# Will this change to a Trainium2 kernel pass its check?

The kernel runs 3 model parts in a row (jina, sd15, granite350) on the 8 cores of one Trainium2 chip. It is written with Tile and Bass and kept as a source tree under src/, which a build step joins into one file. The check builds it, runs it in the instruction-level simulator with the race detector on, and compares the outputs with a reference. The source before the change passes.

## The change

~~~diff
--- a/src/common/consts.py
+++ b/src/common/consts.py
@@ -29,7 +29,7 @@
             k.pool.then(nc.gpsimd.tensor_tensor(out=out, in0=out, in1=k.ident[:size, n * i : n * i + n], op=ALU.add))
     odd = k.stack4.rearrange("p (i w) -> p w i", w=2)[:, 1]
     k.consts_in = k.pool.mark(nc.gpsimd.tensor_copy(out=k.odd4, in_=odd))
-def vectors(k, names, row):
+def vectors(k, names, row, lane=None):
     ticks, first = [], row
     for name, n, width in names:
         src = k.ins[name][:]
@@ -37,7 +37,7 @@
         k.col[name] = row
         for a, b, r in ((0, full * width, full), (full * width, n, 1 if rest else 0)):
             if r:
-                ticks.append(k.stream.load(k.flat[row : row + r, : (b - a) // r], src[a:b].rearrange("(r c) -> r c", r=r), (k.flat_clear,)))
+                ticks.append(k.stream.load(k.flat[row : row + r, : (b - a) // r], src[a:b].rearrange("(r c) -> r c", r=r), (k.flat_clear,), lane))
                 row += r
     return first, row, ticks
 def turn_vectors(k, loaded):
--- a/src/common/stream.py
+++ b/src/common/stream.py
@@ -4,22 +4,23 @@
         self.k, self.n = k, 0
         self.sems = [k.tc.alloc_semaphore(f"load_{i}") for i in range(DEPTH)]
         self.count = [0] * DEPTH
-    def _turn(self, after):
+    def _turn(self, lane, after):
         i = self.n % DEPTH
         self.n += 1
-        self.k.sp.wait(*after)
+        lane.wait(*after)
         if self.count[i]:
-            self.k.sp.wait((self.sems[i], self.count[i]))
+            lane.wait((self.sems[i], self.count[i]))
         self.count[i] += 16
         return self.sems[i], self.count[i]
     def hold(self, *ticks):
         self.k.sp.wait(*ticks)
-    def load(self, out, in_, after=()):
-        sem, n = self._turn(after)
-        self.k.nc.sync.dma_start(out=out, in_=in_).then_inc(sem, 16)
+    def load(self, out, in_, after=(), lane=None):
+        lane = lane or self.k.sp
+        sem, n = self._turn(lane, after)
+        lane.eng.dma_start(out=out, in_=in_).then_inc(sem, 16)
         return sem, n
     def load_by_rank(self, out, source, after=()):
-        sem, n = self._turn(after)
+        sem, n = self._turn(self.k.sp, after)
         for arm in self.k.nc.sync.switch_core_id(n=128):
             self.k.nc.sync.dma_start(out=out, in_=source(arm.logical % 8)).then_inc(sem, 16)
         return sem, n
--- a/src/granite/ffn.py
+++ b/src/granite/ffn.py
@@ -25,10 +25,10 @@
     ticks = [k.dve.mark(nc.vector.scalar_tensor_tensor(out=g.ghn[:, lo:hi], in0=g.gx2[:, lo:hi], scalar=st.ap[:N, 15:16], in1=g.gg_m[:, lo:hi],
                                                        op0=ALU.mult, op1=ALU.mult)) for lo, hi in HALVES]
     st.free = (ticks[-1],)
-    k.pool.wait(ticks[-1])
-    g.x2_in = k.pool.mark(nc.gpsimd.tensor_scalar(out=g.gx2, in0=g.gx2, scalar1=0.25, scalar2=None, op0=ALU.mult))
     yield
     g.h2_in = turned_halves(k, g.ghn, lambda b: g.gh2T[:, 4 * b : 4 * b + 4, :], [(t,) for t in ticks], KT, N)[1]
+    k.act.wait(ticks[-1])
+    g.x2_in = k.act.mark(nc.scalar.activation(out=g.gx2, in_=g.gx2, func=ACTF.Copy, scale=0.25))
     yield
 def up(k, b):
     nc, g = k.nc, k.g
--- a/src/granite/loads.py
+++ b/src/granite/loads.py
@@ -1,12 +1,11 @@
 from src.common.base import rows
 from src.granite.config import E, G
-def caches(k, after):
+def cache(k, n, after):
     g, st = k.g, k.stream
-    g.in_ = {}
-    for n in ("k", "v"):
-        src = k.ins[f"granite350_{n}_past"][:, 0].rearrange("(i w) (p s) e -> s w p i e", s=2, w=2)
-        g.in_[n] = [st.load(getattr(g, f"g{n}c")[:, :, s, E * w : E * w + E], src[s, w], after=after) for s in range(2) for w in range(2)]
-    g.in_["cs"] = [st.load(g.gcs[:, i, :], k.ins[f"granite350_{n}"][0, :].partition_broadcast(64), after=after) for i, n in enumerate(("cos", "sin"))]
+    src = k.ins[f"granite350_{n}_past"][:, 0].rearrange("(i w) (p s) e -> s w p i e", s=2, w=2)
+    g.in_[n] = [st.load(getattr(g, f"g{n}c")[:, :, s, E * w : E * w + E], src[s, w], after=after) for s in range(2) for w in range(2)]
+def turns(k, after):
+    k.g.in_["cs"] = [k.stream.load(k.g.gcs[:, i, :], k.ins[f"granite350_{n}"][0, :].partition_broadcast(64), after=after) for i, n in enumerate(("cos", "sin"))]
 def projections(k, after):
     g, st = k.g, k.stream
     g.in_["qkv"] = [st.load(g.gwqkv[:, :, a:b], rows(k.ins[f"granite350_w_{n}"]), after=after) for n, a, b in (("q", 0, 256), ("k", 256, 320), ("v", 320, 384))]
--- a/src/granite/plan.py
+++ b/src/granite/plan.py
@@ -3,9 +3,9 @@
 from src.granite.config import D, E, FM, G, KT, N, PAIRS, S, X
 PLAN = (
     ("keep", "gx", [N, X], BF), ("keep", "grm", [128, KT, N], BF), ("keep", "grs", [N, D], BF),
-    ("gcache", "gkc", [128, PAIRS, 2, 2 * E], BF), ("gcache", "gvc", [128, PAIRS, 2, 2 * E], BF), ("gcache", "gcs", [N, 2, 32], BF),
+    ("gcache", "gkc", [128, PAIRS, 2, 2 * E], BF), ("gturn", "gvc", [128, PAIRS, 2, 2 * E], BF), ("gcache", "gcs", [N, 2, 32], BF),
     ("gcache", "grot", [N, 2, 2, 32], F32),
-    ("gturn", "gkT", [128, PAIRS, S + 2], BF),
+    ("gcache", "gkT", [128, PAIRS, S + 2], BF),
     ("gqkv", "gwqkv", [128, KT, 384], BF), ("gqkv", "gqb", [128, 2, 16, 128], BF),
     ("gact", "gxn", [N, X], BF), ("gact", "gxT", [128, 5, N], BF), ("gcache", "gt1", [N, 5, 2, 32], F32), ("gcache", "gt2", [N, 5, 2, 32], F32),
     ("gact", "gqd", [N, 5, 2, E], BF), ("gact", "gvn", [N, E], BF), ("gact", "gvx", [128, 2, 128], BF), ("gact", "gst", [128, 2, 8], F32),
@@ -17,6 +17,7 @@
 )
 def rings(k):
     g = k.g
+    g.in_ = {}
     g.st, g.p, g.act = (Ring(g, n, split(2)) for n in ("gst", "gp", "gact"))
     g.weights_in = [None] * 2
 
--- a/src/jina/loads.py
+++ b/src/jina/loads.py
@@ -17,17 +17,16 @@
     order = np.array(order, np.float32).reshape(2, 1, T)
     table = k.nc.inline_tensor(order, name="jina_order")
     query = k.nc.inline_tensor(np.ascontiguousarray(-order[:, 0, :OWN].reshape(2, 3, 128).transpose(0, 2, 1)), name="jina_query")
+    k.first_vectors = vectors(k, FIRST, 0, k.act)
     for half, out, weights in ((0, j.jx, "vk"), (1, j.jx_other, "q")):
         for a, n in ((0, 1), (1, 2)):
             j.x_in += [st.load_by_rank(out[:, a : a + n, :], x_rows(k, half, a, n))] * n
-            if half == 0:
-                take(weights[a])
+        for w in weights:
+            take(w)
         if half == 0:
-            k.first_vectors = vectors(k, FIRST, 0)
             j.posk_row = st.load_by_rank(quadrants(j.jposk), lambda me: table[me % 2, 0, :].partition_broadcast(4), (k.rows_clear,))
             j.posq_in = st.load_by_rank(j.jposq, lambda me: query[me % 2])
             j.slope_row = st.load(j.jslope[:, 0:3], ins["jina_slope"][:].partition_broadcast(128))
-    take("q")
 def small(k):
     j, st = k.j, k.stream
     for n in ("g_a", "b_a"):
--- a/src/schedule.py
+++ b/src/schedule.py
@@ -20,33 +20,31 @@
     loads.small(k)
     k.vectors = consts.vectors(k, jconfig.VECTORS + sconfig.VECTORS + gconfig.VECTORS, 64)
     loads.later(k)
-    consts.warm(k, 8)
+    consts.warm(k, 9)
 def project(k):
     j = k.j
     qkv.tile(k, 0)
-    consts.warm(k, 10)
-    for t in (1, 2):
-        qkv.tile(k, t)
-        qkv.values(k, t - 1)
+    consts.warm(k, 14)
+    qkv.tile(k, 1)
+    qkv.tile(k, 2)
+    consts.warm(k, 6)
+    qkv.values(k, 0)
     consts.turn_vectors(k, k.first_vectors)
     qkv.prepare(k)
+    qkv.values(k, 1)
     attend.positions(k)
+    qkv.values(k, 2)
     qkv.keys(k, 0)
-    gaps = [attend.gaps(k, 0)]
+    qkv.tile(k, 3)
+    gaps = [attend.gaps(k, t) for t in range(3)]
     j.made = [attend.bias(k, gaps[0], hd) for hd in range(3)]
-    for t in (3, 4, 5):
+    for t in (4, 5):
         qkv.tile(k, t)
         qkv.values(k, t - 1)
     qkv.keys(k, 1)
     qkv.queries(k, 0, 128)
     heads = iter([(t, hd) for hd in range(3) for t in (1, 2)])
     j.ahead = lambda n: j.made.extend(attend.bias(k, gaps[t], hd) for t, hd in [next(heads) for _ in range(n)])
-    def filler():
-        qkv.values(k, 5)
-        qkv.queries(k, 128, 384)
-        consts.turn_vectors(k, k.vectors)
-        gaps.extend(attend.gaps(k, t) for t in (1, 2))
-    return filler
 def last(k):
     return tuple((lane.sem, lane.n) for lane in (k.pe, k.act, k.dve, k.pool))
 def others(k):
@@ -76,19 +74,20 @@
             keys.turned(k, i, k.dve if i % 2 else k.act, after)
         k.arena.use(k, "main")
     return go
-def jina(k, filler):
+def jina(k):
     j, s, port, f = k.j, k.s, k.port, hands(k)
-    steps(attend.first_tile(k, filler), None, None, None, lambda: j.ahead(3))
+    steps(attend.first_tile(k, lambda: qkv.values(k, 5)), None, None, None, lambda: j.ahead(3), None, None, f("0:3"), None, None, f("0:3"))
+    qkv.queries(k, 128, 384)
+    consts.turn_vectors(k, k.vectors)
     k.arena.use(k, "main")
     k.stream.hold(port["jm0"].here())
     loads.last(k)
     s.w_in = {}
     sloads.take(k, ("g_a", "b_a", "wk", "wq", "wv", "wo"))
+    f("4:10")()
+    j.ga_in, j.ba_in = (consts.spread_row(k, getattr(j, f"j{n}"), j.w_in[n]) for n in ("g_a", "b_a"))
     f("4:8")()
-    j.ga_in, j.ba_in = (consts.spread_row(k, getattr(j, f"j{n}"), j.w_in[n]) for n in ("g_a", "b_a"))
-    f("4:5")()
-    steps(proj.tile(k, 0), None, None, None, f("4:3"), None, f("0:2"))
-    k.nc.scalar.preload_act_table_set(GELU)
+    steps(proj.tile(k, 0), None, None, None, lambda: (k.nc.scalar.preload_act_table_set(GELU), f("4:4")()), None, f("0:3"))
     steps(ffn.up(k, (0,)))
     k.nc.scalar.preload_act_table_set(EXP)
     f("1:0")()
@@ -96,14 +95,14 @@
     steps(ffn.down(k, 0))
     j.gm_in, j.bm_in = (consts.spread_row(k, getattr(j, f"j{n}"), j.w_in[n]) for n in ("g_m", "b_m"))
     sloads.spread(k, "g_a", "b_a")
-    f("3:6 3:5 3:6")()
-    steps(finish.tiles(k, (0,), j.jy0), f("2:4"), None, None, f("0:6"))
-    steps(first.normed(k, j.y_in), f("0:6"))
+    f("3:8 3:8 3:10")()
+    steps(finish.tiles(k, (0,), j.jy0), f("2:8"), None, None, f("0:8"))
+    steps(first.normed(k, j.y_in), f("0:10"))
     k.stream.hold(port["js0"].here())
     sloads.take(k, ("mem", "wck", "wcv"), (j.q_in, j.k_in, j.v_in))
     sloads.take(k, ("g_c", "b_c"))
     sloads.biases(k)
-    f("4:6 4:4 4:4 2:4")()
+    f("4:8 4:8 4:8 2:6")()
 def sd15(k):
     j, s, port, f = k.j, k.s, k.port, hands(k)
     turned = first.turned(k, port["sh"].here())
@@ -111,40 +110,44 @@
     k.stream.hold(port["sh"].here())
     sloads.take(k, ("wcq", "wco", "g_m", "b_m", "wgate"))
     sloads.spread(k, "g_c", "b_c")
-    f("0:4")()
+    f("0:5")()
     kT = sattend.keys(k, (*turned, s.w_in["wk"]))
     qT = sattend.queries(k, s.swq, (*turned, s.w_in["wq"]))
     v = sattend.values(k, (*turned, s.w_in["wv"]))
-    f("0:2")()
-    steps(sattend.attend(k, port["srm"], s.skT, lambda r: s.sv[:, r, :], 256, (kT, qT, v), s.smix, s.srm), f("0:14"))
+    f("0:3")()
+    steps(sattend.attend(k, port["srm"], s.skT, lambda r: s.sv[:, r, :], 256, (kT, qT, v), s.smix, s.srm), f("0:18"))
     send(k, port["y0"], ONE, finish.moves_rows(k, (0,), j.jy0), senders=8)
     sattend.memory(k)
     k.back.until(38)
     attended = last(k)
-    f("2:6 2:4")()
+    f("2:8 2:10")()
     k.stream.hold(port["srm"].here())
+    gloads.cache(k, "k", attended + tuple(port[p].gone() for p in ("jm0", "jm1", "jm2")))
     sloads.take(k, ("wup", "wdown"))
-    gloads.caches(k, attended + tuple(port[p].gone() for p in ("jm0", "jm1", "jm2")))
+    gloads.turns(k, attended)
     sloads.spread(k, "g_m", "b_m")
     steps(output.output(k, port["srm"], s.srm, s.swo, "sd15_b_o", s.sx, (s.sg_c, [s.gc_in]), (s.sb_c, [s.bc_in]), (port["sx"].here(), s.w_in["wo"], s.w_in["b_o"])),
-          f("0:8"), f("1:6 1:0"), f("0:3"))
+          f("0:10"), f("1:8 1:0"), f("0:3"))
     qT = sattend.queries(k, s.swcq, (*s.hT_in, s.w_in["wcq"]))
-    f("0:3")()
-    steps(sattend.attend(k, port["src"], s.skTm, lambda r: s.svm, 128, (qT, s.mem_in), s.smixc, s.src), f("0:8"), f("1:0"))
-    f("2:8 2:8")()
+    f("0:4")()
+    steps(sattend.attend(k, port["src"], s.skTm, lambda r: s.svm, 128, (qT, s.mem_in), s.smixc, s.src), f("0:12"), f("1:0"))
+    f("2:4")()
+    turn(k, attended, 0, 1, 2, 3)()
+    f("2:10")()
     k.stream.hold(port["src"].here())
     steps(output.output(k, port["src"], s.src, s.swco, "sd15_b_co", s.sx2, (s.sg_m, [s.gm_in]), (s.sb_m, [s.bm_in]), (s.x2_in, s.w_in["wco"], s.w_in["b_co"])),
-          f("0:8"), f("1:6 1:0"), f("0:3"))
-    turning = last(k)
-    k.nc.scalar.preload_act_table_set(GELU)
+          f("0:10"), lambda: (k.nc.scalar.preload_act_table_set(GELU), f("1:8 1:0")()), f("0:3"))
+    crossed = last(k)
     steps(sffn.up(k))
+    turn(k, attended, 4, 5)()
     sffn.down(k)
+    gloads.cache(k, "v", crossed)
     f("1:0")()
     projected = last(k)
     gloads.projections(k, projected)
     keys.clear_queries(k, projected)
     keys.rotation(k)
-    f("3:0")()
+    f("3:4")()
     k.stream.hold(port["srs"].here())
     gloads.output(k, last(k))
     odd, rows = sffn.total(k, port["srs"].here())
@@ -153,27 +156,28 @@
     keys.gain(k)
     f("4:0")()
     k.nc.scalar.preload_act_table_set(EXP)
-    turn(k, turning, 0, 1, 2, 3)()
-    j.up_over = last(k)
+    turn(k, attended, 6, 7)()
+    over = last(k)
     for n in ("gate", "up"):
-        gloads.ffn(k, n, j.up_over)
+        gloads.ffn(k, n, over)
 def granite(k):
     j, port, f = k.j, k.port, hands(k)
-    steps(gqkv.project(k, port["gx"].here()), turn(k, (), 4, 5), turn(k, (), 6, 7))
-    steps(gqkv.rotate(k), f("2:0"))
+    steps(gqkv.project(k, port["gx"].here()), f("0:8"), f("0:4"))
+    steps(gqkv.rotate(k), f("0:6"), f("0:2"))
     gqkv.new_values(k)
     got = [gattend.scores(k, t) for t in range(2)]
-    steps(gattend.weights(k, 0, *got[0]), f("2:0"))
-    steps(gattend.weights(k, 1, *got[1]), f("2:0"))
+    steps(gattend.weights(k, 0, *got[0]))
+    steps(gattend.weights(k, 1, *got[1]), f("0:4"))
     gattend.mixing(k)
-    gloads.ffn(k, "down", last(k) + tuple(port[p].gone() for p in ("js1", "js2")))
-    f("5:8")()
-    steps(gffn.output(k, port["grm"].here(), (j.y_in,)), f("0:8"), f("0:6"), f("0:4"))
-def end(k):
-    port, f = k.port, hands(k)
+    f("6:4")()
+    over = last(k)
+    gloads.ffn(k, "down", over + tuple(port[p].gone() for p in ("js1", "js2")))
+    steps(gffn.output(k, port["grm"].here(), over), f("0:10"), f("0:8"), f("0:4"))
     hidden = [gffn.up(k, b) for b in range(2)]
     send(k, port["grs"], HALF, gffn.moves(k), (gffn.down(k, hidden),))
-    f("0:20")()
+    f("5:10")()
+def end(k):
+    port = k.port
     send(k, port["y2"], ONE, gffn.moves_rows(k), gffn.total(k, port["grs"].here()), senders=8)
     exchange.settle(k)
 def run(tc, ins, outs):
@@ -195,7 +199,8 @@
         k.back = Background(k, others(k))
         with section(k, "jina"):
             start(k)
-            jina(k, project(k))
+            project(k)
+            jina(k)
         with section(k, "sd15"):
             sd15(k)
         with section(k, "granite"):
~~~

## Review

This read asks what the head of src/schedule.py holds before the change.

~~~text
$ cat -n src/schedule.py | sed -n '1,80p'
1	from contextlib import ExitStack
2	from src.common import consts, exchange
3	from src.common.arena import Arena
4	from src.common.background import Background, steps, weave
5	from src.common.base import BF, Kit
6	from src.common.exchange import ALL, HALF, ONE, send
7	from src.common.section import deliver, lanes, section
8	from src.common.stream import Stream
9	from src.granite import attend as gattend, config as gconfig, ffn as gffn, keys, loads as gloads, plan as gplan, qkv as gqkv
10	from src.jina import attend, config as jconfig, ffn, finish, loads, plan as jplan, proj, qkv
11	from src.sd15 import attend as sattend, config as sconfig, ffn as sffn, first, loads as sloads, output, plan as splan
12	PORTS = "jm0 jm1 jm2 js0 js1 js2 y0 sh sx srm src srs y1 gx grm grs y2".split()
13	EXP, GELU = "natural_log_exp_and_others", "gelu_apprx_tanh_and_others"
14	def start(k):
15	    j, s = k.j, k.s
16	    k.nc.scalar.preload_act_table_set(EXP)
17	    consts.build(k)
18	    consts.clear_rows(k, j.jposk, j.jg_a, j.jb_a, j.jg_m, j.jb_m, s.sg_a, s.sb_a, s.sg_c, s.sb_c, s.sg_m, s.sb_m)
19	    loads.early(k)
20	    loads.small(k)
21	    k.vectors = consts.vectors(k, jconfig.VECTORS + sconfig.VECTORS + gconfig.VECTORS, 64)
22	    loads.later(k)
23	    consts.warm(k, 8)
24	def project(k):
25	    j = k.j
26	    qkv.tile(k, 0)
27	    consts.warm(k, 10)
28	    for t in (1, 2):
29	        qkv.tile(k, t)
30	        qkv.values(k, t - 1)
31	    consts.turn_vectors(k, k.first_vectors)
32	    qkv.prepare(k)
33	    attend.positions(k)
34	    qkv.keys(k, 0)
35	    gaps = [attend.gaps(k, 0)]
36	    j.made = [attend.bias(k, gaps[0], hd) for hd in range(3)]
37	    for t in (3, 4, 5):
38	        qkv.tile(k, t)
39	        qkv.values(k, t - 1)
40	    qkv.keys(k, 1)
41	    qkv.queries(k, 0, 128)
42	    heads = iter([(t, hd) for hd in range(3) for t in (1, 2)])
43	    j.ahead = lambda n: j.made.extend(attend.bias(k, gaps[t], hd) for t, hd in [next(heads) for _ in range(n)])
44	    def filler():
45	        qkv.values(k, 5)
46	        qkv.queries(k, 128, 384)
47	        consts.turn_vectors(k, k.vectors)
48	        gaps.extend(attend.gaps(k, t) for t in (1, 2))
49	    return filler
50	def last(k):
51	    return tuple((lane.sem, lane.n) for lane in (k.pe, k.act, k.dve, k.pool))
52	def others(k):
53	    j = k.j
54	    yield from weave(2, *(attend.tile(k, t, lambda: j.made.pop(0)) for t in (1, 2)))
55	    yield from proj.tile_apart(k, 1)
56	    yield from proj.tile_apart(k, 2)
57	    yield from ffn.up(k, (1, 2))
58	    yield from ffn.down(k, 1)
59	    yield from ffn.down(k, 2)
60	    yield from finish.tiles(k, (1, 2), j.jy12)
61	    send(k, k.port["y0"], ONE, finish.moves_rows(k, (1, 2), j.jy12), (j.y_in,), senders=8)
62	    yield
63	def hands(k):
64	    def f(plan):
65	        def go():
66	            for n, m in (p.split(":") for p in plan.split()):
67	                k.back.fill(int(n))
68	                if int(m):
69	                    consts.warm(k, int(m))
70	        return go
71	    return f
72	def turn(k, after, *which):
73	    def go():
74	        k.arena.use(k, "back")
75	        for i in which:
76	            keys.turned(k, i, k.dve if i % 2 else k.act, after)
77	        k.arena.use(k, "main")
78	    return go
79	def jina(k, filler):
80	    j, s, port, f = k.j, k.s, k.port, hands(k)
~~~

The listing holds start, project, the background generator others, which hands advances in pieces, and the head of jina. This read asks how the memory plan of granite places gkc, gvc, gkT and gcs before the change.

~~~text
$ cat -n src/granite/plan.py | sed -n '1,40p'
1	from src.common.base import BF, F32
2	from src.common.order import Ring, split
3	from src.granite.config import D, E, FM, G, KT, N, PAIRS, S, X
4	PLAN = (
5	    ("keep", "gx", [N, X], BF), ("keep", "grm", [128, KT, N], BF), ("keep", "grs", [N, D], BF),
6	    ("gcache", "gkc", [128, PAIRS, 2, 2 * E], BF), ("gcache", "gvc", [128, PAIRS, 2, 2 * E], BF), ("gcache", "gcs", [N, 2, 32], BF),
7	    ("gcache", "grot", [N, 2, 2, 32], F32),
8	    ("gturn", "gkT", [128, PAIRS, S + 2], BF),
9	    ("gqkv", "gwqkv", [128, KT, 384], BF), ("gqkv", "gqb", [128, 2, 16, 128], BF),
10	    ("gact", "gxn", [N, X], BF), ("gact", "gxT", [128, 5, N], BF), ("gcache", "gt1", [N, 5, 2, 32], F32), ("gcache", "gt2", [N, 5, 2, 32], F32),
11	    ("gact", "gqd", [N, 5, 2, E], BF), ("gact", "gvn", [N, E], BF), ("gact", "gvx", [128, 2, 128], BF), ("gact", "gst", [128, 2, 8], F32),
12	    ("gact", "gp", [128, 2, S + 2], BF), ("gact", "gpT", [128, 2, 2, 128], BF), ("gact", "gdn", [128, 2, 128], BF), ("gact", "gmix", [128, 2, N], BF),
13	    ("gout", "gwo", [128, KT, D], BF), ("gout", "gg_m", [N, D], BF), ("gffn", "gwgate", [128, KT, 128 * FM], BF), ("gffn", "gwup", [128, KT, 128 * FM], BF),
14	    ("gffn", "ghn", [N, D], BF), ("gffn", "gwdown", [128, FM, D], BF), ("gffn", "gx2", [N, D], F32),
15	    ("gffn", "gh2T", [128, KT, N], BF), ("gffn", "gpart", [N, D], BF),
16	    ("gact", "gact", [128, 2, 128], F32), ("gact", "ghid", [128, FM, N], BF), ("gffn", "gy", [16, D], BF),
17	)
18	def rings(k):
19	    g = k.g
20	    g.st, g.p, g.act = (Ring(g, n, split(2)) for n in ("gst", "gp", "gact"))
21	    g.weights_in = [None] * 2
~~~

gkc and gvc stand in group gcache and gkT in gturn before the change, so the swap changes two groups. This read asks which other regions overlap gcache and gturn and how tiles are placed inside a region.

~~~text
$ cat -n src/common/arena.py | sed -n '1,53p'
1	from contextlib import ExitStack
2	from concourse import mybir
3	from src.common.base import BF, F32, Space
4	from src.common.order import Ring
5	ZONES = {
6	    "keep": (0, 28928),
7	    "att": (28928, 43200),
8	    "pro": (72128, 16896),
9	    "ffn": (89024, 54336),
10	    "short": (143360, 20736),
11	    "sd": (164096, 47104),
12	    "gcache": (28928, 43200), "gqkv": (72128, 16896), "gffn": (89024, 54336),
13	    "sact": (143360, 13824), "sfirst": (157184, 6912), "slate": (157184, 6912),
14	    "gturn": (164096, 16512), "gact": (180608, 11200), "gout": (191808, 19200),
15	}
16	SIZE = 212736
17	class Arena:
18	    def __init__(self, k, stack: ExitStack):
19	        self.nc, self.tensors, self.dram = k.nc, [], []
20	        self.base = -(-k.nc.sbuf_base // 32) * 32
21	        stack.enter_context(k.nc.sbuf_tensor("arena", [128, SIZE // 4], F32))
22	        self.used = {z: 0 for z in ZONES}
23	        self.psum = stack.enter_context(k.nc.psum_tensor("banks", [128, 8, 512], F32))
24	        k.tensors["psum"] = self.psum
25	    def place(self, space, zone, name, shape, dtype):
26	        first, size = ZONES[zone]
27	        at = self.used[zone]
28	        n = mybir.dt.size(dtype)
29	        for d in shape[1:]:
30	            n *= d
31	        self.used[zone] = at + -(-n // 32) * 32
32	        assert self.used[zone] <= size, f"zone {zone} is full at {name}: {self.used[zone]}"
33	        t = self.nc.alloc_sbuf_tensor_at(name, list(shape), dtype, offset=self.base + first + at)
34	        self.tensors.append(t)
35	        space.tensors[name] = t
36	    def fill(self, space, plan):
37	        for zone, name, shape, dtype in plan:
38	            self.place(space, zone, name, shape, dtype)
39	    def named(self):
40	        names, Space.named = Space.named, set()
41	        return [t[:] for t in [*self.tensors, self.psum, *self.dram] if t.name in names]
42	    def rows(self, k, i, shape):
43	        t = self.nc.dram_tensor(f"rows_{i}", list(shape), BF)
44	        self.dram.append(t)
45	        k.tensors[f"y{i}"] = t
46	    def banks(self, k):
47	        one = Ring(k, "psum", lambda p: [p[:, i, :] for i in range(4)])
48	        two = Ring(k, "psum", lambda p: [p[:, 4:6, :], p[:, 6:8, :]])
49	        low, high = one.part(0, 1), one.part(2, 3)
50	        self.sets = {"all": (low, high, two), "main": (high, high, two.part(0)), "back": (low, low, two.part(1))}
51	        self.use(k, "all")
52	    def use(self, k, name):
53	        k.tr, k.mm, k.acc = self.sets[name]
~~~

The region table lies in src/common/arena.py and granite's sizes depend on constants. This read asks for the values of PAIRS, S, E, N and KT in src/granite/config.py.

~~~text
$ cat -n src/granite/config.py | sed -n '1,16p'
1	B, D, G, E, S, F = 128, 1024, 4, 64, 256, 2048
2	EPS = 1e-6
3	SCALE = 0.0625
4	RES = 0.263
5	KT = D // 128
6	N = B // 2
7	PAIRS = N // 2
8	FM = F // 4 // 128
9	X = 640
10	_Q = ("core_a", "core_b")
11	SPEC = {
12	    "granite350_w_q": (None, _Q), "granite350_w_k": (None, _Q), "granite350_w_v": (None, _Q),
13	    "granite350_k_past": ("hbm", _Q, None, None), "granite350_v_past": ("hbm", _Q, None, None),
14	    "granite350_w_gate": (None, _Q), "granite350_w_up": (None, _Q), "granite350_w_down": (_Q, None),
15	}
16	VECTORS = [("granite350_g_a", 1024, 128)]
~~~

The imports of src/schedule.py show jina's plan as one more user of the regions. This read asks which jina tiles lie in the regions that gcache, gturn and gffn may overlap.

~~~text
$ cat -n src/jina/plan.py | sed -n '1,25p'
1	from src.common.base import BF, F32
2	from src.common.order import Ring, split
3	from src.jina.config import D, FM, KT, OWN, T
4	PLAN = (
5	    ("keep", "jrm", [128, 3, 6, 128], BF), ("keep", "jrs", [128, 3, D], BF),
6	    ("short", "jx_other", [128, 3, D], BF), ("short", "jxT", [128, KT, T], BF),
7	    ("short", "jwq", [128, KT, 192], BF), ("short", "jwk", [128, KT, 192], BF), ("short", "jwv", [128, KT, 192], BF),
8	    ("att", "jkT", [128, 2, T], BF), ("att", "jqT", [128, 2, OWN], BF), ("att", "jv", [128, 6, 192], BF),
9	    ("att", "jposk", [128, T], F32), ("att", "jposq", [128, 3], F32), ("att", "jslope", [128, 4], BF), ("att", "jslopef", [128, 4], F32),
10	    ("att", "jgap", [128, 3, T], F32), ("att", "jbias", [128, 3, T], F32), ("att", "js", [128, 2, T], F32),
11	    ("att", "jp", [128, 2, T], BF), ("att", "jpT", [128, 2, 6, 128], BF), ("att", "jst", [128, 4, 4], F32),
12	    ("att", "jmix", [128, 2, 192], BF), ("att", "jmab", [128, 3, 128], BF), ("att", "jmc", [64, 3, 128], BF),
13	    ("pro", "jx", [128, 3, D], BF), ("pro", "jwo", [128, 6, D], BF), ("pro", "jg_a", [128, D], BF), ("pro", "jb_a", [128, D], BF),
14	    ("ffn", "jwgate", [128, KT, 128 * FM], BF), ("ffn", "jwup", [128, KT, 128 * FM], BF), ("ffn", "jwdown", [128, FM, D], BF),
15	    ("ffn", "jg_m", [64, D], BF), ("ffn", "jb_m", [64, D], BF),
16	    ("ffn", "jx1", [128, 3, D], BF), ("ffn", "jx1T", [128, KT, OWN], BF),
17	    ("ffn", "jhid", [128, FM, OWN], BF), ("ffn", "jg", [128, 2, 256], F32),
18	    ("ffn", "jpart", [128, 3, D], BF), ("ffn", "jy0", [32, D], BF), ("ffn", "jy12", [64, D], BF),
19	)
20	def rings(k):
21	    j = k.j
22	    j.bias, j.s, j.p, j.pT = (Ring(j, n, split(c)) for n, c in (("jbias", 3), ("js", 2), ("jp", 2), ("jpT", 2)))
23	    j.st, j.gact = Ring(j, "jst", split(4)), Ring(j, "jg", split(2))
24	    j.mix, j.gap = Ring(j, "jmix", split(2)), Ring(j, "jgap", split(3))
25	    j.xT_in, j.x1T_in, j.hid_in = [None] * 6, [None] * 3, [None] * 3
~~~

The scaling of gx2 moves from Pool to Activation after the turned halves. This read asks who writes, reads and waits for gx2 and ghn in src/granite/ffn.py.

~~~text
$ cat -n src/granite/ffn.py | sed -n '1,79p'
1	from src.common.base import ACTF, ALU
2	from src.common.blocks import copy, product, turned_halves
3	from src.granite.config import D, FM, KT, N, RES, X
4	from src.granite.qkv import inverse_rms
5	HALVES = ((0, 512), (512, 1024))
6	PARTS = ((0, 512, 0), (512, X, 512), (X, D, 0))
7	def output(k, arrived, after):
8	    nc, g = k.nc, k.g
9	    k.dve.wait(*after)
10	    acc = k.acc.take(k.pe)
11	    k.pe.wait(arrived, g.in_["o"])
12	    done = [k.pe.mark(product(k, acc.ap[:N, b, :], [(g.grm[:, c, :], g.gwo[:, c, lo:hi]) for c in range(KT)])) for b, (lo, hi) in enumerate(HALVES)]
13	    yield
14	    for lo, hi, at in PARTS:
15	        b = lo // 512
16	        k.dve.wait(done[b])
17	        inst = nc.vector.scalar_tensor_tensor(out=g.gx2[:, lo:hi], in0=acc.ap[:N, b, lo - 512 * b : hi - 512 * b], scalar=RES,
18	                                              in1=g.gx[:, at : at + hi - lo], op0=ALU.mult, op1=ALU.add)
19	    tick = k.dve.then(inst)
20	    acc.free = (tick,)
21	    st = k.ln_ring.take(k.dve, k.act)
22	    root = inverse_rms(k, st.ap, [(g.gx2[:, lo:hi], g.ghn[:, lo:hi]) for lo, hi in HALVES], tick)
23	    yield
24	    k.dve.wait(root, g.in_["g_m"])
25	    ticks = [k.dve.mark(nc.vector.scalar_tensor_tensor(out=g.ghn[:, lo:hi], in0=g.gx2[:, lo:hi], scalar=st.ap[:N, 15:16], in1=g.gg_m[:, lo:hi],
26	                                                       op0=ALU.mult, op1=ALU.mult)) for lo, hi in HALVES]
27	    st.free = (ticks[-1],)
28	    k.pool.wait(ticks[-1])
29	    g.x2_in = k.pool.mark(nc.gpsimd.tensor_scalar(out=g.gx2, in0=g.gx2, scalar1=0.25, scalar2=None, op0=ALU.mult))
30	    yield
31	    g.h2_in = turned_halves(k, g.ghn, lambda b: g.gh2T[:, 4 * b : 4 * b + 4, :], [(t,) for t in ticks], KT, N)[1]
32	    yield
33	def up(k, b):
34	    nc, g = k.nc, k.g
35	    mm = k.mm.take(k.pe)
36	    k.pe.wait(g.in_["gate"], g.in_["up"], *g.h2_in)
37	    for c, w in ((0, g.gwgate), (1, g.gwup)):
38	        for m in range(2):
39	            at = 128 * (2 * b + m)
40	            inst = product(k, mm.ap[:, 128 * c + N * m : 128 * c + N * m + N], [(w[:, i, at : at + 128], g.gh2T[:, i, :]) for i in range(KT)])
41	    a = g.act.take(k.act)
42	    k.act.wait(k.pe.mark(inst))
43	    tick = k.act.mark(nc.scalar.activation(out=a.ap, in_=mm.ap[:, 0:128], func=ACTF.Silu))
44	    k.dve.wait(tick)
45	    tick = k.dve.mark(nc.vector.tensor_tensor(out=g.ghid[:, 2 * b : 2 * b + 2, :], in0=mm.ap[:, 128:256].rearrange("p (m t) -> p m t", m=2),
46	                                              in1=a.ap.rearrange("p (m t) -> p m t", m=2), op=ALU.mult))
47	    mm.free = a.free = (tick,)
48	    return tick
49	def down(k, hidden):
50	    nc, g = k.nc, k.g
51	    acc = k.acc.take(k.pe)
52	    k.pe.wait(g.in_["down"], *hidden)
53	    done = [k.pe.mark(product(k, acc.ap[:N, b, :], [(g.ghid[:, m, :], g.gwdown[:, m, lo:hi]) for m in range(FM)])) for b, (lo, hi) in enumerate(HALVES)]
54	    k.dve.wait(g.x2_in)
55	    for b, (lo, hi) in enumerate(HALVES):
56	        k.dve.wait(done[b])
57	        inst = nc.vector.scalar_tensor_tensor(out=g.gpart[:, lo:hi], in0=acc.ap[:N, b, :], scalar=RES, in1=g.gx2[:, lo:hi], op0=ALU.mult, op1=ALU.add)
58	    tick = k.dve.mark(inst)
59	    acc.free = (tick,)
60	    return tick
61	def moves(k):
62	    def of(me):
63	        lo = 16 * (me // 2)
64	        return [(to, k.g.gpart[16 * (to // 2) : 16 * (to // 2) + 16, :], k.g.grs[lo : lo + 16, :], 4) for to in range(me % 2, 8, 2)]
65	    return of
66	def total(k, arrived):
67	    g, ticks = k.g, []
68	    acc = k.acc.take(k.pe)
69	    k.pe.wait(arrived)
70	    for b, ((lo, hi), lane) in enumerate(zip(HALVES, (k.act, k.dve))):
71	        lane.wait(k.pe.mark(product(k, acc.ap[:16, b, :], [(k.stack16, g.grs[:, lo:hi])])))
72	        ticks.append(copy(k, lane, g.gy[:, lo:hi], acc.ap[:16, b, :]))
73	    acc.free = tuple(ticks)
74	    return ticks
75	def moves_rows(k):
76	    def of(me):
77	        at = 64 * (me % 2) + 16 * (me // 2)
78	        return [(0, k.g.gy, k.y2[at : at + 16, :], 8)]
79	    return of
~~~

The old f("5:8") ran ahead of gffn.output, while the change leaves five background steps behind it. This read asks which jina tiles finish.tiles reads, and in how many steps.

~~~text
$ cat -n src/jina/finish.py | sed -n '1,33p'
1	from src.common import norm
2	from src.common.blocks import product
3	from src.jina.config import EPS, first
4	from src.jina.proj import HALVES
5	def tiles(k, ts, out):
6	    j = k.j
7	    n = 32 * len(ts)
8	    acc = k.acc.take(k.pe)
9	    k.pe.wait(k.consts_in, *(k.port[f"js{t}"].here() for t in ts))
10	    done = []
11	    for b, (lo, hi) in enumerate(HALVES):
12	        for i, t in enumerate(ts):
13	            mm = product(k, acc.ap[32 * i : 32 * i + 32, b, :384], [(k.stack4, j.jrs[:, t, lo:hi])])
14	        done.append(k.pe.mark(mm))
15	    yield
16	    st = k.ln_ring.take(k.dve, k.act)
17	    parts = [(acc.ap[:n, b, :384],) * 2 + HALVES[b] for b in (0, 1)]
18	    for b in (0, 1):
19	        tick = norm.stats(k, st.ap, b, parts[b][0], done[b])
20	    tick = norm.moments(k, st.ap, tick, 2, n)
21	    yield
22	    root = norm.inverse_root(k, st.ap, tick, n, EPS)
23	    yield
24	    k.dve.wait(j.gm_in, j.bm_in)
25	    ready = norm.gained(k, out, parts, st.ap, root, j.jg_m, j.jb_m, n)
26	    acc.free = st.free = (ready[-1],)
27	    j.y_in = ready[-1]
28	    yield
29	def moves_rows(k, ts, out):
30	    def of(me):
31	        q, h = me // 2, me % 2
32	        return [(0, out[32 * i : 32 * i + 32, :], k.y0[first(h, t) + 32 * q : first(h, t) + 32 * q + 32, :], 8 // len(ts)) for i, t in enumerate(ts)]
33	    return of
~~~

The background ends with ffn.up, ffn.down, finish.tiles and a send, and gffn lies over the zone ffn. This read asks how many steps ffn.up and ffn.down yield, and which tiles they read.

~~~text
$ cat -n src/jina/ffn.py | sed -n '1,57p'
1	from src.common.base import ACTF, ALU
2	from src.common.blocks import copy, product
3	from src.common.consts import bias_pair, column
4	from src.common.exchange import HALF, send
5	from src.jina.config import FM, KT
6	from src.jina.proj import HALVES
7	def up(k, ts):
8	    nc, j = k.nc, k.j
9	    lo, hi = 128 * ts[0], 128 * ts[-1] + 128
10	    n = hi - lo
11	    k.pe.wait(j.w_in["gate"], j.w_in["up"], *(tick for t in ts for tick in j.x1T_in[t]))
12	    def gate(m, mm, done):
13	        g = j.gact.take(k.act)
14	        k.act.wait(done)
15	        tick = k.act.mark(nc.scalar.activation(out=g.ap[:, :n], in_=mm.ap[:, :n], func=ACTF.Gelu_apprx_tanh, bias=column(k, "jina_b_gate", m)))
16	        k.dve.wait(tick)
17	        tick = k.dve.mark(nc.vector.scalar_tensor_tensor(out=j.jhid[:, m, lo:hi], in0=mm.ap[:, 256 : 256 + n], scalar=column(k, "jina_b_up", m),
18	                                                         in1=g.ap[:, :n], op0=ALU.add, op1=ALU.mult))
19	        mm.free = g.free = (tick,)
20	        for t in ts:
21	            j.hid_in[t] = tick
22	    behind = None
23	    for m in range(FM):
24	        mm = k.mm.take(k.pe)
25	        for c, w in ((0, j.jwgate), (1, j.jwup)):
26	            inst = product(k, mm.ap[:, 256 * c : 256 * c + n], [(w[:, i, 128 * m : 128 * m + 128], j.jx1T[:, i, lo:hi]) for i in range(KT)])
27	        done = k.pe.mark(inst)
28	        if behind:
29	            gate(*behind)
30	        behind = m, mm, done
31	        yield
32	    gate(*behind)
33	    yield
34	def down(k, t):
35	    j = k.j
36	    acc = k.acc.take(k.pe)
37	    k.pe.wait(j.w_in["down"], j.w_in["b_down"])
38	    for b, (lo, hi) in enumerate(HALVES):
39	        product(k, acc.ap[:, b, :384], [bias_pair(k, "jina_b_down", lo, hi, True), (k.quarter, j.jx1[:, t, lo:hi])], closes=False)
40	    k.pe.wait(j.hid_in[t])
41	    done, ticks = [], []
42	    for b, (lo, hi) in enumerate(HALVES):
43	        pairs = [(j.jhid[:, m, 128 * t : 128 * t + 128], j.jwdown[:, m, lo:hi]) for m in range(FM)]
44	        done.append(k.pe.mark(product(k, acc.ap[:, b, :384], pairs, opens=False)))
45	        yield
46	    for b, (lo, hi) in enumerate(HALVES):
47	        lane = (k.act, k.dve)[b]
48	        lane.wait(done[b])
49	        ticks.append(copy(k, lane, j.jpart[:, t, lo:hi], acc.ap[:, b, :384]))
50	    acc.free = tuple(ticks)
51	    send(k, k.port[f"js{t}"], HALF, moves(k, t), ticks)
52	    yield
53	def moves(k, t):
54	    def of(me):
55	        lo = 32 * (me // 2)
56	        return [(to, k.j.jpart[32 * (to // 2) : 32 * (to // 2) + 32, t, :], k.j.jrs[lo : lo + 32, t, :], 4) for to in range(me % 2, 8, 2)]
57	    return of
~~~

The attention part of the background takes 38 steps. This read asks how many steps proj.tile_apart yields.

~~~text
$ cat -n src/jina/proj.py | sed -n '1,53p'
1	from src.common import norm
2	from src.common.base import ACTF, ALU
3	from src.common.consts import bias_pair
4	from src.common.blocks import product, turned_halves
5	from src.jina.config import D, EPS, KT
6	HALVES = ((0, 384), (384, 768))
7	def product_and_moments(k, t, out):
8	    j = k.j
9	    acc = k.acc.take(k.pe)
10	    k.pe.wait(*j.wo_in, j.w_in["b_o"], j.x_in[t], k.consts_in)
11	    done = []
12	    for b, (lo, hi) in enumerate(HALVES):
13	        product(k, acc.ap[:, b, :384], [bias_pair(k, "jina_b_o", lo, hi), (k.ident, j.jx[:, t, lo:hi])], closes=False)
14	    k.pe.wait(k.port[f"jm{t}"].here())
15	    for b, (lo, hi) in enumerate(HALVES):
16	        done.append(k.pe.mark(product(k, acc.ap[:, b, :384], [(j.jrm[:, t, p, :], j.jwo[:, p, lo:hi]) for p in range(KT)], opens=False)))
17	        yield
18	    parts = [(acc.ap[:, b, :384],) * 2 + HALVES[b] for b in (0, 1)]
19	    st = k.ln_ring.take(k.dve, k.act)
20	    for b in (0, 1):
21	        tick = norm.stats(k, st.ap, b, parts[b][0], done[b])
22	    tick = norm.moments(k, st.ap, tick, 2, 128)
23	    yield
24	    root = norm.inverse_root(k, st.ap, tick, 128, EPS)
25	    yield
26	    out += [acc, parts, st, root]
27	def tile(k, t):
28	    j, got = k.j, []
29	    yield from product_and_moments(k, t, got)
30	    acc, parts, st, root = got
31	    k.dve.wait(j.ga_in, j.ba_in)
32	    ready = norm.gained(k, j.jx1[:, t, :], parts, st.ap, root, j.jg_a, j.jb_a, 128)
33	    acc.free = st.free = (ready[-1],)
34	    yield
35	    j.x1T_in[t] = turned_halves(k, j.jx1[:, t, :], lambda b: j.jx1T[:, 3 * b : 3 * b + 3, 128 * t : 128 * t + 128], [(r,) for r in ready])[1]
36	    yield
37	def tile_apart(k, t):
38	    nc, j, got = k.nc, k.j, []
39	    yield from product_and_moments(k, t, got)
40	    acc, parts, st, root = got
41	    out = j.jx1[:, t, :]
42	    k.dve.wait(root)
43	    k.act.wait(k.dve.mark(nc.vector.scalar_tensor_tensor(out=st.ap[:, 11:12], in0=st.ap[:, 12:13], scalar=-1.0, in1=st.ap[:, 15:16], op0=ALU.mult, op1=ALU.mult)))
44	    for v, _, lo, hi in parts:
45	        tick = k.act.mark(nc.scalar.activation(out=out[:, lo:hi], in_=v, func=ACTF.Identity, scale=st.ap[:, 15:16], bias=st.ap[:, 11:12]))
46	    acc.free = st.free = (tick,)
47	    yield
48	    k.pool.wait(tick, j.ga_in, j.ba_in)
49	    k.pool.then(nc.gpsimd.tensor_tensor(out=out, in0=out, in1=j.jg_a, op=ALU.mult))
50	    tick = k.pool.mark(nc.gpsimd.tensor_tensor(out=out, in0=out, in1=j.jb_a, op=ALU.add))
51	    yield
52	    j.x1T_in[t] = turned_halves(k, out, lambda b: j.jx1T[:, 3 * b : 3 * b + 3, 128 * t : 128 * t + 128], ((tick,), (tick,)), lanes=(k.act, k.act))[1]
53	    yield
~~~

The numbers of steps and the sizes depend on constants of jina. This read asks for D, KT, FM, T and OWN.

~~~text
$ cat -n src/jina/config.py | sed -n '1,17p'
1	T, D, F = 768, 768, 3072
2	EPS = 1e-5
3	SCALE = 0.125
4	HEADS, E = 3, 64
5	KT = D // 128
6	OWN = T // 2
7	FM = F // 4 // 128
8	_Q = ("core_a", "core_b")
9	SPEC = {
10	    "jina_w_q": (None, _Q), "jina_w_k": (None, _Q), "jina_w_v": (None, _Q),
11	    "jina_b_q": (_Q,), "jina_b_k": (_Q,), "jina_b_v": (_Q,), "jina_slope": (_Q,),
12	    "jina_w_gate": (None, _Q), "jina_w_up": (None, _Q), "jina_b_gate": (_Q,), "jina_b_up": (_Q,), "jina_w_down": (_Q, None),
13	}
14	FIRST = [("jina_b_k", 192, 128), ("jina_b_q", 192, 128), ("jina_b_v", 192, 128)]
15	VECTORS = [("jina_b_gate", 768, 128), ("jina_b_up", 768, 128)]
16	def first(h, t):
17	    return 128 * h if t == 0 else 256 + 256 * h + 128 * (t - 1)
~~~

others yields 38, 14, 7, 6, 4 and 1 steps, so 70, and after f("6:4") the count is 65: finish.tiles and its reads of jg_m and jb_m follow gffn.output. This read asks which engine norm.gained reads them on.

~~~text
$ cat -n src/common/norm.py | sed -n '1,20p'
1	from src.common.base import ACTF, ALU
2	def stats(k, st, i, ap, *ticks):
3	    k.dve.wait(*ticks)
4	    return k.dve.mark(k.nc.vector.bn_stats(out=st[: ap.shape[0], 6 * i : 6 * i + 6], in_=ap))
5	def moments(k, st, tick, parts, n):
6	    k.dve.wait(tick)
7	    return k.dve.then(k.nc.vector.bn_aggr(out=st[:n, 12:14], in_=st[:n, 0 : 6 * parts]))
8	def inverse_root(k, st, tick, n, eps, scale=1.0):
9	    nc = k.nc
10	    k.act.wait(tick)
11	    k.act.then(nc.scalar.activation(out=st[:n, 14:15], in_=st[:n, 13:14], func=ACTF.Ln, bias=eps, scale=scale))
12	    return k.act.mark(nc.scalar.activation(out=st[:n, 15:16], in_=st[:n, 14:15], func=ACTF.Exp, scale=-0.5))
13	def gained(k, out, parts, st, root, gain, bias, n):
14	    nc = k.nc
15	    for v, tmp, lo, hi in parts:
16	        inst = nc.vector.scalar_tensor_tensor(out=tmp, in0=v, scalar=st[:n, 12:13], in1=gain[:n, lo:hi], op0=ALU.subtract, op1=ALU.mult)
17	    k.dve.then(inst)
18	    k.dve.wait(root)
19	    return [k.dve.mark(nc.vector.scalar_tensor_tensor(out=out[:n, lo:hi], in0=tmp, scalar=st[:n, 15:16], in1=bias[:n, lo:hi],
20	                                                      op0=ALU.mult, op1=ALU.add)) for _, tmp, lo, hi in parts]
~~~

gx2 and the pair jg_m and jb_m share bytes by the two plans. norm.gained reads jg_m and jb_m on DVE, after the DVE and Activation writes of gx2 in program order. This search asks whether lib/concourse tracks which tensor wrote the bytes of a read.

~~~text
$ grep -rnE '(another|different|other) (tensor|tile)|(tensor|tile) (was|has been|is) (released|freed|overwritten)|last written (by|through|as)|uninitiali[sz]ed read|read of (uninit|unwritten|stale)' lib/concourse
(library or docs, not printed)
~~~

lib/concourse/bass_interp_rust.pyi lines 461 and 462 showed that a read must by default find bytes last written through its own tensor, and otherwise raises. With the old f("5:8") moved behind gffn.output, this run asks whether the read of jg_m and jb_m stops it.

## Verdict

1. Background steps: attention 38, tile_apart 2 x 7, ffn.up 7, ffn.down 2 x 3, finish.tiles 4, send 1, so 70. Old fills reached 70 before gffn.output, which waited for j.y_in. New fills stand at 65 after f("6:4"); f("5:10") follows granite's send, and gffn.output's argument after is now over, taken at 65, in place of j.y_in.
2. Zones ffn and gffn both start at 89024. jwgate, jwup and jwdown take 3 x 9216 = 27648; jg_m lies at 27648-29184, jb_m at 29184-30720. gwgate and gwup take 16384, ghn 2048, gwdown 8192, so gx2 lies at 26624-30720, over both. DVE writes gx2 (src/granite/ffn.py 17) before finish.tiles reads them in norm.gained. DVE's waits and x2_in order the accesses, so a race is unlikely, but the bytes are gx2's and bass_interp_rust.pyi 461-462 says such a read raises by default. This weighs most.
3. gwdown and gate/up: ffn.down ends at 65, ffn.up at 59, before their loads. Closed.
4. gkT ends at 33536 of att, jmab starts at 41632; attended follows 38 steps. Closed.
5. gx2's scaling waits for ticks[-1], down waits for x2_in. Closed.

Forecast: bad read.

## The check

~~~text
tile_stack_jina_sd15_granite350.py: 35 modules, 1612 lines
E   concourse.bass_interp.WorkerFailure: Worker process crashed during simulation: 1 (exit code 1), 5 (exit code 1), 7 (exit code 1)
E   Worker 1 raised RuntimeError: Attempt to read data for sbuf tensor timed_kernel/jg_m_138 (id: 51) accessed memory that's potentially conflicting with
E     - timed_kernel/gx2_218 (debug: Some(OpDebugInfo(OpDebugInfoData { op_name: None, tensorizer_id: None, filename: Some("tile_stack_jina_sd15_granite350.py"), lineno: Some(102), bass_funcname: Some("common_arena__Arena.place"), kernel_name: Some("test_tile_stack_jina_sd15_granite350:timed_kernel"), 
E    [len(self.mem_ids) = 136]
E   caused by RuntimeError: in instruction I-8395: OpDebugInfo(OpDebugInfoData { op_name: None, tensorizer_id: None, filename: Some("tile_stack_jina_sd15_granite350.py"), lineno: Some(804), bass_funcname: Some("common_norm__gained"), kernel_name: Some("test_tile_stack_jina_sd15_granite350:timed_kernel"), 
E   (The other workers' errors are in this exception's `raised`, and on stderr.)
1 failed
~~~

## Finding the cause

The output names jg_m read in norm.gained with gx2 written over it, as computed from the plans. This read asks where y0 is delivered and whether the five late background steps fit the end of the granite section.

~~~text
$ cat -n src/schedule.py | sed -n '158,212p'
158	    k.nc.scalar.preload_act_table_set(EXP)
159	    turn(k, attended, 6, 7)()
160	    over = last(k)
161	    for n in ("gate", "up"):
162	        gloads.ffn(k, n, over)
163	def granite(k):
164	    j, port, f = k.j, k.port, hands(k)
165	    steps(gqkv.project(k, port["gx"].here()), f("0:8"), f("0:4"))
166	    steps(gqkv.rotate(k), f("0:6"), f("0:2"))
167	    gqkv.new_values(k)
168	    got = [gattend.scores(k, t) for t in range(2)]
169	    steps(gattend.weights(k, 0, *got[0]))
170	    steps(gattend.weights(k, 1, *got[1]), f("0:4"))
171	    gattend.mixing(k)
172	    f("6:4")()
173	    over = last(k)
174	    gloads.ffn(k, "down", over + tuple(port[p].gone() for p in ("js1", "js2")))
175	    steps(gffn.output(k, port["grm"].here(), over), f("0:10"), f("0:8"), f("0:4"))
176	    hidden = [gffn.up(k, b) for b in range(2)]
177	    send(k, port["grs"], HALF, gffn.moves(k), (gffn.down(k, hidden),))
178	    f("5:10")()
179	def end(k):
180	    port = k.port
181	    send(k, port["y2"], ONE, gffn.moves_rows(k), gffn.total(k, port["grs"].here()), senders=8)
182	    exchange.settle(k)
183	def run(tc, ins, outs):
184	    k = Kit(tc, ins, outs)
185	    with ExitStack() as stack:
186	        k.arena = Arena(k, stack)
187	        for space, plan in ((k, consts.PLAN), (k.j, jplan.PLAN), (k.s, splan.PLAN), (k.g, gplan.PLAN)):
188	            k.arena.fill(space, plan)
189	        k.arena.banks(k)
190	        jplan.rings(k)
191	        splan.rings(k)
192	        gplan.rings(k)
193	        consts.rings(k)
194	        for i, out in enumerate(outs):
195	            k.arena.rows(k, i, out.shape)
196	        lanes(k)
197	        k.stream = Stream(k)
198	        exchange.ports(k, PORTS)
199	        k.back = Background(k, others(k))
200	        with section(k, "jina"):
201	            start(k)
202	            project(k)
203	            jina(k)
204	        with section(k, "sd15"):
205	            sd15(k)
206	        with section(k, "granite"):
207	            granite(k)
208	        deliver(k, "y0", k.port["y0"], k.y0, outs[0])
209	        deliver(k, "y1", k.port["y1"], k.y1, outs[1])
210	        with section(k, "end"):
211	            end(k)
212	        deliver(k, "y2", k.port["y2"], k.y2, outs[2])
~~~

The late finish.tiles uses Ln and Exp on Activation after the Silu of gffn.up, if it stays behind. This search asks whether Silu has its own preload_act_table_set in src.

~~~text
$ grep -rnE 'def preload_act_table_set|preload_act_table_set\(|Silu|ln_ring' src
src/schedule.py:16:    k.nc.scalar.preload_act_table_set(EXP)
src/schedule.py:90:    steps(proj.tile(k, 0), None, None, None, lambda: (k.nc.scalar.preload_act_table_set(GELU), f("4:4")()), None, f("0:3"))
src/schedule.py:92:    k.nc.scalar.preload_act_table_set(EXP)
src/schedule.py:139:          f("0:10"), lambda: (k.nc.scalar.preload_act_table_set(GELU), f("1:8 1:0")()), f("0:3"))
src/schedule.py:158:    k.nc.scalar.preload_act_table_set(EXP)
src/common/consts.py:85:    k.ln_ring = Ring(k, "ln", split(4))
src/jina/proj.py:19:    st = k.ln_ring.take(k.dve, k.act)
src/jina/finish.py:16:    st = k.ln_ring.take(k.dve, k.act)
src/sd15/first.py:9:    st = k.ln_ring.take(k.dve, k.act)
src/sd15/output.py:17:    st = k.ln_ring.take(k.dve, k.act)
src/granite/ffn.py:21:    st = k.ln_ring.take(k.dve, k.act)
src/granite/ffn.py:43:    tick = k.act.mark(nc.scalar.activation(out=a.ap, in_=mm.ap[:, 0:128], func=ACTF.Silu))
src/granite/qkv.py:16:    st = k.ln_ring.take(k.dve, k.act)
~~~

Whether a table is loaded without a preload has not been shown yet. This search asks what the documents say of preload_act_table_set.

~~~text
$ grep -rnE preload_act_table_set docs
(nothing)
~~~

The placement of gx2 needs a place whose earlier tiles are finished at step 65. This read asks for the plan of granite as it now stands.

~~~text
$ cat -n src/granite/plan.py | sed -n '1,24p'
1	from src.common.base import BF, F32
2	from src.common.order import Ring, split
3	from src.granite.config import D, E, FM, G, KT, N, PAIRS, S, X
4	PLAN = (
5	    ("keep", "gx", [N, X], BF), ("keep", "grm", [128, KT, N], BF), ("keep", "grs", [N, D], BF),
6	    ("gcache", "gkc", [128, PAIRS, 2, 2 * E], BF), ("gturn", "gvc", [128, PAIRS, 2, 2 * E], BF), ("gcache", "gcs", [N, 2, 32], BF),
7	    ("gcache", "grot", [N, 2, 2, 32], F32),
8	    ("gcache", "gkT", [128, PAIRS, S + 2], BF),
9	    ("gqkv", "gwqkv", [128, KT, 384], BF), ("gqkv", "gqb", [128, 2, 16, 128], BF),
10	    ("gact", "gxn", [N, X], BF), ("gact", "gxT", [128, 5, N], BF), ("gcache", "gt1", [N, 5, 2, 32], F32), ("gcache", "gt2", [N, 5, 2, 32], F32),
11	    ("gact", "gqd", [N, 5, 2, E], BF), ("gact", "gvn", [N, E], BF), ("gact", "gvx", [128, 2, 128], BF), ("gact", "gst", [128, 2, 8], F32),
12	    ("gact", "gp", [128, 2, S + 2], BF), ("gact", "gpT", [128, 2, 2, 128], BF), ("gact", "gdn", [128, 2, 128], BF), ("gact", "gmix", [128, 2, N], BF),
13	    ("gout", "gwo", [128, KT, D], BF), ("gout", "gg_m", [N, D], BF), ("gffn", "gwgate", [128, KT, 128 * FM], BF), ("gffn", "gwup", [128, KT, 128 * FM], BF),
14	    ("gffn", "ghn", [N, D], BF), ("gffn", "gwdown", [128, FM, D], BF), ("gffn", "gx2", [N, D], F32),
15	    ("gffn", "gh2T", [128, KT, N], BF), ("gffn", "gpart", [N, D], BF),
16	    ("gact", "gact", [128, 2, 128], F32), ("gact", "ghid", [128, FM, N], BF), ("gffn", "gy", [16, D], BF),
17	)
18	def rings(k):
19	    g = k.g
20	    g.in_ = {}
21	    g.st, g.p, g.act = (Ring(g, n, split(2)) for n in ("gst", "gp", "gact"))
22	    g.weights_in = [None] * 2
~~~

y0 is delivered after the granite section, so the late steps fit there, and Silu already runs in src without its own preload, though that tables load by themselves stays only likely. This run asks whether separated bytes cure the read of jg_m.

The message names a read of jg_m in norm.gained whose bytes gx2 wrote. jg_m and jb_m lie at 27648-30720 of zone ffn, gx2 at 26624-30720 of zone gffn, both starting at 89024. src/jina/finish.py line 25 reads jg_m and jb_m in background step 69, the last of finish.tiles, which takes steps 66-69. Formerly f("5:8") ran these ahead of gffn.output, which waited for j.y_in. The change leaves the count at 65 at that point, passes over instead, and runs f("5:10") after gffn.down, so gx2 is written first. Moving gx2 alone would slide gpart onto jg_m. The patch puts gx2 in gcache (36096 + 4096 = 40192 of 43200), gpart in gqkv (14336 + 2048 = 16384 of 16896) and gy in gact (8288 + 2048 = 10336 of 11200); gh2T then ends at 27648, where jg_m starts.

~~~diff
--- a/src/granite/plan.py
+++ b/src/granite/plan.py
@@ -11,9 +11,9 @@
     ("gact", "gqd", [N, 5, 2, E], BF), ("gact", "gvn", [N, E], BF), ("gact", "gvx", [128, 2, 128], BF), ("gact", "gst", [128, 2, 8], F32),
     ("gact", "gp", [128, 2, S + 2], BF), ("gact", "gpT", [128, 2, 2, 128], BF), ("gact", "gdn", [128, 2, 128], BF), ("gact", "gmix", [128, 2, N], BF),
     ("gout", "gwo", [128, KT, D], BF), ("gout", "gg_m", [N, D], BF), ("gffn", "gwgate", [128, KT, 128 * FM], BF), ("gffn", "gwup", [128, KT, 128 * FM], BF),
-    ("gffn", "ghn", [N, D], BF), ("gffn", "gwdown", [128, FM, D], BF), ("gffn", "gx2", [N, D], F32),
-    ("gffn", "gh2T", [128, KT, N], BF), ("gffn", "gpart", [N, D], BF),
-    ("gact", "gact", [128, 2, 128], F32), ("gact", "ghid", [128, FM, N], BF), ("gffn", "gy", [16, D], BF),
+    ("gffn", "ghn", [N, D], BF), ("gffn", "gwdown", [128, FM, D], BF), ("gcache", "gx2", [N, D], F32),
+    ("gffn", "gh2T", [128, KT, N], BF), ("gqkv", "gpart", [N, D], BF),
+    ("gact", "gact", [128, 2, 128], F32), ("gact", "ghid", [128, FM, N], BF), ("gact", "gy", [16, D], BF),
 )
 def rings(k):
     g = k.g
~~~

The kernel likely passes. jg_m and jb_m no longer share a byte with a granite tile, and the old tiles under gx2, gpart and gy were last read before over. The late background steps keep their overlap. The remaining risk is an unseen order between granite's last sends and finish.tiles.

~~~text
tile_stack_jina_sd15_granite350.py: 35 modules, 1612 lines
Relative error of output 0 in the simulator: 4.811e-03
Relative error of output 1 in the simulator: 7.692e-03
Relative error of output 2 in the simulator: 8.052e-03
1 passed
~~~

## Why

In src/schedule.py the change moved the last five background steps from before gffn.output to after the send of grs, and gffn.output waited for over instead of j.y_in. In src/granite/plan.py gx2 lay at bytes 26624-30720 of zone gffn, over jg_m and jb_m at 27648-30720 of zone ffn; both zones start at 89024. gffn.output therefore wrote gx2 before finish.tiles read jg_m through norm.gained. The failing run names jg_m, gx2 and common_norm__gained. The patch moved gx2 to gcache, gpart to gqkv and gy to gact, kept the late steps, and passed; the runs do not isolate the three moves from one another. Carry away: with shared bytes, the kernel held where finish.tiles came before gffn.output and failed where it came after, and the later order held once jg_m and jb_m shared no bytes with granite's tiles.

Read before the verdict: src/schedule.py:1-80, src/granite/plan.py:1-40, src/common/arena.py:1-53, src/granite/config.py:1-16, src/jina/plan.py:1-25, src/granite/ffn.py:1-79, src/jina/finish.py:1-33, src/jina/ffn.py:1-57, src/jina/proj.py:1-53, src/jina/config.py:1-17, src/common/norm.py:1-20.
